# Will this change to a Trainium2 kernel pass its check?

The kernel runs 3 model parts in a row (bitnet, griffin, tinyllama) on the 8 cores of one Trainium2 chip. It is written with Tile and Bass and kept as a source tree under src/, which a build step joins into one file. The check builds it, runs it in the instruction-level simulator with the race detector on, and compares the outputs with a reference. The source before the change passes.

## The change

~~~diff
--- a/src/banks.py
+++ b/src/banks.py
@@ -1,10 +1,10 @@
 BANKS = {
     "turn": (0, 1, 2, 3, 4, 5, 6),
-    "kv": (7, 0),
-    "kvt": (1, 2, 3),
+    "kv": (7, 0, 1),
+    "vt": (2,),
     "spread": (4,),
     "angle": (5, 6),
-    "q": (7, 0, 1),
+    "q": (3, 0, 1),
     "kT": (2, 3, 4),
     "s": (4, 5, 6, 7, 0, 1),
     "pT": (2, 3),
--- a/src/bitnet/angles.py
+++ b/src/bitnet/angles.py
@@ -12,19 +12,18 @@
     for rows, tiles in ((slice(0, P), slice(0, 2)), (slice(0, 64), slice(2, 3))):
         k.nc.gpsimd.tensor_copy(angles[rows, :, tiles, 64:128], angles[rows, :, tiles, 0:64])
 def turn_angles(k, angles, rspread):
-    nc, tables = k.nc, {}
+    nc, tables = k.nc, []
     for i, name in enumerate(("cos", "sin")):
         ps = k.arena.half("angle")
         for t, (t0, n) in enumerate(TOKENS):
             transpose(k, ps[:, t0 : t0 + n], angles[:n, i, t, :])
-        q, keys = k.tile(f"b_{name}_q"), k.tile(f"b_{name}_k")
-        scale = k.scaled_sign[:] if i else SCALE
-        nc.vector.scalar_tensor_tensor(q[:], ps[:, 0:T], scale, rspread[:], op0=OP.mult, op1=OP.mult)
-        nc.vector.tensor_scalar(keys[:], ps[:, 0:T], k.consts.sign[:] if i else 1.0, None, op0=OP.mult)
-        tables[name] = (q[:], keys[:])
-    half = [k.tile(f"b_{n}_half") for n in ("cos", "sin")]
-    for out, n in zip(half, ("cos", "sin")):
-        at = k.rank_dve.at(k.rank_dve.half * HALF, HALF)
-        nc.vector.tensor_copy(out[:], tables[n][0][:, at])
-    return {"q": (tables["cos"][0], tables["sin"][0]), "k": (tables["cos"][1], tables["sin"][1]), "half": [t[:] for t in half]}
+        tables.append(k.tile(f"b_{name}_all"))
+        scale = k.scaled_sign[:] if i else SCALE**0.5
+        nc.vector.scalar_tensor_tensor(tables[i][:], ps[:, 0:T], scale, rspread[:], op0=OP.mult, op1=OP.mult)
+    return [t[:] for t in tables]
+def half_tables(k, tables):
+    half, at = [k.tile(f"b_{n}_half") for n in ("cos", "sin")], k.rank_dve.at(k.rank_dve.half * HALF, HALF)
+    for out, table in zip(half, tables):
+        k.nc.vector.tensor_copy(out[:], table[:, at])
+    return [t[:] for t in half]
 
--- a/src/bitnet/attend.py
+++ b/src/bitnet/attend.py
@@ -53,18 +53,23 @@
         k.nc.tensor.matmul(ps[:, first:width], values[r][:m], pT[:m, r, first:width], start=r == 0, stop=r == 2)
     evacuate(k, out[:], ps[:, 0:width], engine="act")
     return out
-def attend(k, ex, chunks, queries, keys, every, pair):
-    values = [[every[:, r, 1, 512:640] if i == 2 else pair[:, r, 1, :] for r in range(3)] for i in range(3)]
+def attend(k, ex, chunks, queries, keys, values, last_head):
+    keys, values = [keys, keys], [values, values]
     slots = [chunks[0][:], chunks[1][:], chunks[2][:].rearrange("p a (b t) -> p (a b) t", b=2)]
     p, pT = {}, {}
     banks = scores(k, 0, queries[0], keys[0])
+    values_of = lambda i: [values[i][:, r, :] for r in range(3)]
     for i in range(4):
         if i < 3:
             p[i] = rows(k, i, banks)
         if i < 2:
-            banks = scores(k, i + 1, queries[i + 1], keys[int(i == 1)])
+            banks = scores(k, i + 1, queries[i + 1], keys[i + 1])
         if i > 0:
-            ex.gather(slots[i - 1], mix(k, i - 1, pT[i - 1], values[i - 1])[:])
+            ex.gather(slots[i - 1], mix(k, i - 1, pT[i - 1], values_of(i - 1))[:])
         if i < 3:
             pT[i] = turn(k, i, p[i])
+        if i == 0:
+            made = last_head()
+            keys.append(made[0])
+            values.append(made[1])
 
--- a/src/bitnet/config.py
+++ b/src/bitnet/config.py
@@ -4,7 +4,7 @@
 D = 2560
 TILES = 20
 KV_HEADS = 5
-KV_SHARE = 80
+KV_SHARE = 16
 SCALE = 0.088388348
 TOKENS = token_tiles(T)
 HALF_TOKENS = token_tiles(HALF)
--- a/src/bitnet/embed.py
+++ b/src/bitnet/embed.py
@@ -7,7 +7,7 @@
     x = k.ins["bitnet_x"]
     tiles = [k.tile(f"b_x{t}") for t in range(3)]
     for tile, (t0, n) in zip(tiles, TOKENS):
-        k.stream.issue(tile, [(tile[:n, :], x[t0 : t0 + n, :])])
+        k.nc.scalar.dma_start(out=tile[:n, :], in_=x[t0 : t0 + n, :])
     gain = k.tile("b_gain_bf")
     k.nc.scalar.dma_start(out=gain[:], in_=k.ins["bitnet_g_a"].rearrange("(p k) -> p k", k=TILES))
     return tiles, gain
--- a/src/bitnet/layer.py
+++ b/src/bitnet/layer.py
@@ -1,56 +1,59 @@
 from src.bitnet import angles, attend, embed, ffn, qkv, wo
 from src.bitnet.config import D, SCALE
-from src.common.base import OP
+from src.common.base import OP, P
 from src.common.consts import Consts
 from src.common.exchange import exchange
 from src.common.handover import HandOver
 from src.common.kernel import Rank
 from src.common.norms import Rstd
 from src.common.warm import keep_warm, prepare
-from src.windows import AFTER_KEYS, AFTER_MIX, IN_BRANCHES, IN_UP, QUERY, START
+from src.windows import AFTER_MIX, IN_BRANCHES, IN_UP, START
 def load(k):
     x, gain = embed.load_input(k)
+    k.rank = Rank(k.nc.sync)
+    k.stream.window(START)
     k.rank_dve = Rank(k.nc.vector)
     k.consts = Consts(k)
     mask = attend.make_mask(k)
     prepare(k)
-    k.stream.window(START)
-    k.rank = Rank(k.nc.sync)
-    k.stream.window(QUERY)
     table = angles.load_angles(k)
     angles.double(k, table)
     return x, gain, table, mask
-def keys_and_values(k, x, gain):
+def turned_input(k, x, gain):
     k.sums = k.tile("b_ss")
     embed.squares(k, x, 0, "act")
     embed.squares(k, x, 1, "dve")
     hT = embed.turn_input(k, x, gain)
     embed.squares(k, x, 2, "act")
-    rstd = embed.norm(k)
-    raw = k.tile("b_kv_raw")
-    with exchange(k, [raw]) as ex:
-        turned = qkv.keys_values(k, hT, k.stream["b_wkv"])
-        qkv.send_keys_values(k, ex, turned, rstd, raw)
-    return hT, rstd, raw
-def query_heads(k, hT, rstd, table, mask):
+    return hT, embed.norm(k)
+def project(k, hT, rstd, table, mask):
+    w, gathered = k.stream, [k.tile(f"b_{n}4T") for n in "kv"]
+    keys = qkv.project_all(k, "kv", hT, w["b_wk"])
+    ps = qkv.project_all(k, "kv", hT, w["b_wv"])
+    vT = k.tile("b_vT")
+    k.nc.scalar.copy(vT[:], ps)
     k.scaled_sign = k.tile("b_scaled_sign")
-    k.nc.vector.tensor_scalar(k.scaled_sign[:], k.consts.sign[:], SCALE, None, op0=OP.mult)
+    k.nc.vector.tensor_scalar(k.scaled_sign[:], k.consts.sign[:], SCALE**0.5, None, op0=OP.mult)
     tables = angles.turn_angles(k, table, embed.spread_norm(k, rstd))
-    k.mask = attend.half_mask(k, mask)
-    half = k.tile("b_hT_half")
-    embed.take_half(k, half[:], hT)
+    with exchange(k, gathered) as ex:
+        share = slice(0, 2 * qkv.KV_SHARE)
+        qkv.send_last_head(k, ex, qkv.project_all(k, "kv", hT, w["b_w4"], share), gathered)
+    keys = qkv.rotate_keys(k, 0, keys, tables)
+    values = qkv.turn_values(k, 0, vT, rstd)
+    half_tables, k.mask, half = angles.half_tables(k, tables), attend.half_mask(k, mask), k.tile("b_hT_half")
     queries = []
     for i in range(3):
-        ps = qkv.project_query(k, i, half if i == 2 else hT, k.stream["b_wq"])
-        queries.append(qkv.rotate_query(k, i, ps, tables))
-    return queries, tables
-def attention(k, queries, tables, raw):
-    every = qkv.order_keys_values(k, raw)
-    pair = qkv.pair_heads(k, every)
-    keys = qkv.turn_keys(k, every, pair, tables)
+        if i == 2:
+            embed.take_half(k, half[:], hT)
+        ps = qkv.project_all(k, "q", half if i == 2 else hT, w["b_wq"], slice(i * P, (i + 1) * P))
+        queries.append(qkv.rotate_query(k, i, ps, half_tables if i == 2 else tables))
+    def last_head():
+        return qkv.rotate_keys(k, 1, gathered[0], tables, in_psum=False), qkv.turn_values(k, 1, gathered[1], rstd)
+    return queries, keys, values, last_head
+def attention(k, *projected):
     chunks = [k.tile(f"b_mix{i}") for i in range(3)]
     with exchange(k, chunks) as ex:
-        attend.attend(k, ex, chunks, queries, keys, every, pair)
+        attend.attend(k, ex, chunks, *projected)
     return chunks
 def feed_forward(k, x1, handover, meanwhile):
     w = k.stream
@@ -74,12 +77,10 @@
     return y, handover
 def run(k, after_keys, meanwhile):
     x, gain, table, mask = load(k)
-    hT, rstd, raw = keys_and_values(k, x, gain)
-    k.stream.window(AFTER_KEYS, raw[:, 0, :])
     own = embed.load_own_input(k)
     after_keys()
-    queries, tables = query_heads(k, hT, rstd, table, mask)
-    chunks = attention(k, queries, tables, raw)
+    hT, rstd = turned_input(k, x, gain)
+    chunks = attention(k, *project(k, hT, rstd, table, mask))
     k.stream.window(AFTER_MIX, chunks[2][:, 0, :])
     xT = embed.turn_own_input(k, *own)
     k.vectors.turn(k)
--- a/src/bitnet/plan.py
+++ b/src/bitnet/plan.py
@@ -1,4 +1,4 @@
-from src.bitnet.config import HALF, OWN, OWN_HIDDEN, REST_ROWS, T, TILES
+from src.bitnet.config import HALF, KV_SHARE, OWN, OWN_HIDDEN, REST_ROWS, T, TILES
 from src.common.base import BF, F32, P
 from src.common.norms import rstd_plan
 from src.common.stream import weight_plan
@@ -19,30 +19,30 @@
     ("b_xown", [P, 3, 256], BF, 0, 2),
     ("b_xshared", [P, 2, P], BF, 0, 2),
     ("b_ss", [P, 3], F32, 0, 0),
-    ("b_rstd", [P, 3], F32, 0, 1),
+    ("b_rstd", [P, 3], F32, 0, 2),
     ("b_rspread", [P, T], F32, 0, 1),
     ("b_rdiag", [P, T], F32, 0, 1),
     ("b_angles", [P, 2, 3, P], BF, 0, 1),
     ("b_scaled_sign", [P, 1], F32, 0, 1),
     ("b_hT", [P, TILES, T], BF, 0, 1),
     ("b_hT_half", [P, TILES, HALF], BF, 1, 1),
-    *[(f"b_{n}_{use}", [P, T], F32, 1, 1) for n in ("cos", "sin") for use in "qk"],
+    *[(f"b_{n}_all", [P, T], F32, 1, 2) for n in ("cos", "sin")],
     *[(f"b_{n}_half", [P, HALF], F32, 1, 1) for n in ("cos", "sin")],
-    ("b_wkv_0", [P, 2, TILES, 80], BF, 0, 1),
+    *[(f"b_w{n}_0", [P, TILES, P], BF, 0, 1) for n in "kv"],
+    ("b_w4_0", [P, TILES, 2 * KV_SHARE], BF, 0, 1),
     *weight_plan("b_wq", TILES, OWN, 4, 0, 1),
     *weight_plan("b_wo", TILES, OWN, 4, 0, 3),
     *ROWS,
     *[(f"b_xT{i}", [P, WIDTH[i]], BF, 2, 3) for i in THREE],
-    *[(f"b_kvT{i}", [P, T], BF, 1, 1) for i in range(2)],
-    ("b_kv_mine", [P, 3, 160], BF, 1, 1),
-    ("b_kv_raw", [P, 8, 480], BF, 1, 1),
-    ("b_kv", [P, 3, 2, 640], BF, 1, 2),
-    ("b_kv_pair", [P, 3, 2, P], BF, 1, 2),
+    ("b_vT", [P, T], BF, 1, 1),
+    ("b_kv4_mine", [2 * KV_SHARE, T], BF, 1, 1),
+    *[(f"b_{n}4T", [P, T], BF, 1, 2) for n in "kv"],
+    *[(f"b_v{i}", [P, 3, P], BF, 1, 2) for i in range(2)],
     ("b_mask", [P, 608], BF, 0, 1),
     ("b_mask_half", [P, 2, T], BF, 0, 2),
     *[(f"b_kT{i}", [P, T], BF, 1, 2) for i in range(2)],
     *[(f"b_qT{i}", [P, WIDTH[i]], BF, 1, 2) for i in THREE],
-    *[(f"b_rope_{n}{i}", [P, T], F32, 1, 1) for n in ("sw", "a", "b") for i in range(5)],
+    *[(f"b_rope_{n}{i}", [P, T], F32, 1, 2 if i == 1 else 1) for n in ("sw", "a", "b") for i in range(5)],
     *[(f"b_p{i}_{t}", [P, T], BF, 2, 2) for i in THREE for t in THREE],
     *[(f"b_pT{i}", [P, 3, WIDTH[i]], BF, 2, 2) for i in THREE],
     *[(f"b_stat{i}", [P, 3, 3], F32, 2, 2) for i in THREE],
--- a/src/bitnet/qkv.py
+++ b/src/bitnet/qkv.py
@@ -1,58 +1,33 @@
 from src.bitnet.config import KV_SHARE, T, TILES, TOKENS
 from src.common.base import P
-from src.common.exchange import reads_gathered
+from src.common.exchange import GATHER_ROWS
 from src.common.linear import project
 from src.common.rope import rotate
 from src.common.transpose import evacuate, transpose
-def keys_values(k, hT, weights):
-    banks, out = [k.arena.bank("kv") for _ in range(2)], []
-    for j in range(TILES):
-        for s, ps in enumerate(banks):
-            k.nc.tensor.matmul(ps[:KV_SHARE, 0:T], weights.tiles[0][:, s, j, :], hT[:, j, :], start=j == 0, stop=j == TILES - 1)
-    for s, ps in enumerate(banks):
-        out.append(k.tile(f"b_kvT{s}"))
-        evacuate(k, out[s][:KV_SHARE, :], ps[:KV_SHARE, 0:T], engine=("act", "dve")[s])
+def project_all(k, use, hT, weights, columns=slice(0, P)):
+    ps = k.arena.bank(use)[: columns.stop - columns.start, 0 : hT.shape[2]]
+    project(k, ps, weights, columns, [(j, hT[:, j, :]) for j in range(TILES)])
+    return ps
+def send_last_head(k, ex, ps, gathered):
+    mine = k.tile("b_kv4_mine")
+    evacuate(k, mine[:], ps, engine="act")
+    for i, out in enumerate(gathered):
+        ex.gather(out[:], mine[i * KV_SHARE : (i + 1) * KV_SHARE, :], GATHER_ROWS)
+def turn_values(k, i, vT, rstd):
+    out, ps = k.tile(f"b_v{i}"), k.arena.half("vt")
+    for t, (t0, n) in enumerate(TOKENS):
+        transpose(k, ps[:n, t * P : (t + 1) * P], vT[:, t0 : t0 + n])
+    for t, (t0, n) in enumerate(TOKENS):
+        evacuate(k, out[:n, t, :], ps[:n, t * P : (t + 1) * P], rstd[:n, t : t + 1], engine=("dve", "act", "dve")[t])
     return out
-def send_keys_values(k, ex, turned, rstd, raw):
-    mine = k.tile("b_kv_mine")
-    k.nc.gpsimd.memset(mine[64:128, 2, :], 0.0)
-    for t, (t0, n) in enumerate(TOKENS):
-        ps = k.arena.half("kvt")
-        for s in range(2):
-            transpose(k, ps[:n, s * KV_SHARE : (s + 1) * KV_SHARE], turned[s][:KV_SHARE, t0 : t0 + n])
-        evacuate(k, mine[:n, t, :], ps[:n, 0 : 2 * KV_SHARE], rstd[:n, t : t + 1], engine=("act", "dve", "act")[t])
-    ex.gather(raw[:], mine[:].rearrange("p t c -> p (t c)"))
-def order_keys_values(k, raw):
-    out = k.tile("b_kv")
-    view = raw[:].rearrange("p r (t s c) -> p t s r c", t=3, s=2)
-    engines = (k.nc.vector.tensor_copy, k.nc.scalar.copy, k.nc.gpsimd.tensor_copy)
-    for t in range(3):
-        for s in range(2):
-            copy = engines[(2 * t + s) % 3]
-            reads_gathered(k, copy(out[:, t, s, :].rearrange("p (r c) -> p r c", r=8), view[:, t, s]))
-    return out
-def pair_heads(k, every):
-    out = k.tile("b_kv_pair")
-    k.nc.vector.tensor_copy(out[:], every[:, :, :, k.rank_dve.shared(P)])
-    return out
-def turn_keys(k, every, pair, tables):
-    keys = []
-    for i in range(2):
-        ps = k.arena.half("kT")
-        for t, (t0, n) in enumerate(TOKENS):
-            src = pair[:n, t, 0, :] if i == 0 else every[:n, t, 0, 512:640]
-            transpose(k, ps[:, t0 : t0 + n], src)
-        keys.append(k.tile(f"b_kT{i}"))
-        rotate(k, keys[i][:], ps[:, 0:T], tables["k"], scratch(k, i))
-    return keys
 def scratch(k, i, width=T):
     return [k.tile(f"b_rope_{n}{i}")[:, 0:width] for n in ("sw", "a", "b")]
-def project_query(k, i, hT, weights):
-    ps = k.arena.bank("q")[:, 0 : hT.shape[2]]
-    project(k, ps, weights, slice(i * P, (i + 1) * P), [(j, hT[:, j, :]) for j in range(TILES)])
-    return ps
+def rotate_keys(k, i, keys, tables, in_psum=True):
+    out = k.tile(f"b_kT{i}")
+    rotate(k, out[:], keys, tables, scratch(k, i), in_psum)
+    return out
 def rotate_query(k, i, ps, tables):
     out = k.tile(f"b_qT{i}")
-    rotate(k, out[:], ps, tables["half" if i == 2 else "q"], scratch(k, 2 + i, ps.shape[1]))
+    rotate(k, out[:], ps, tables, scratch(k, 2 + i, ps.shape[1]))
     return out
 
--- a/src/bitnet/weights.py
+++ b/src/bitnet/weights.py
@@ -1,11 +1,14 @@
-from src.bitnet.config import OWN_HIDDEN, REST, REST_AT, SHARED, TILES, TWO
+from src.bitnet.config import KV_SHARE, OWN_HIDDEN, REST, REST_AT, SHARED, TILES, TWO
 from src.common.base import P
 from src.common.stream import by_rows
-def keys_values(k):
-    def pairs(tile):
-        names = ("bitnet_w_k", "bitnet_w_v")
-        return [(tile[:, s], k.ins[n].rearrange("(p k) c -> p k c", k=TILES)) for s, n in enumerate(names)]
-    return [pairs]
+def rows_of(k, weight, columns):
+    return k.ins[weight][:, columns].rearrange("(p k) c -> p k c", k=TILES)
+def pair_head(weight):
+    return lambda k: [lambda tile: [(tile[:], rows_of(k, weight, k.rank.shared(P)))]]
+def last_head(k):
+    columns = k.rank.own(KV_SHARE, 4 * P)
+    halves = (("bitnet_w_k", 0), ("bitnet_w_v", KV_SHARE))
+    return [lambda tile: [(tile[:, :, at : at + KV_SHARE], rows_of(k, n, columns)) for n, at in halves]]
 def own_columns(k, w):
     return [(0, w[:, k.rank.own(TWO)]), (TWO, w[:, k.rank.shared(P, SHARED)])]
 def model_columns(weight, parts, **how):
@@ -40,7 +43,9 @@
         return [full(i) for i in range(3)] + [rest]
     return load
 LOADS = [
-    ("b_wkv", keys_values),
+    ("b_wk", pair_head("bitnet_w_k")),
+    ("b_wv", pair_head("bitnet_w_v")),
+    ("b_w4", last_head),
     ("b_wq", model_columns("bitnet_w_q", 4, pattern="(p k) c -> p k c", k=TILES)),
     ("b_wo", model_columns("bitnet_w_o", 4)),
     ("b_wg", model_rows("bitnet_w_gate", 4)),
--- a/src/common/rope.py
+++ b/src/common/rope.py
@@ -1,10 +1,11 @@
-from src.common.base import AF, OP
-def rotate(k, out, in_, tables, scratch):
+from src.common.base import OP
+def rotate(k, out, in_, tables, scratch, in_psum=True):
     nc = k.nc
     cos, sin = tables
     swapped, a, b = scratch
-    nc.scalar.activation(swapped[0:64], in_[64:128], AF.Copy)
-    nc.scalar.activation(swapped[64:128], in_[0:64], AF.Copy)
+    copy = nc.scalar.copy if in_psum else nc.gpsimd.tensor_copy
+    copy(swapped[0:64], in_[64:128])
+    copy(swapped[64:128], in_[0:64])
     nc.vector.tensor_tensor(a, in_, cos, op=OP.mult)
     nc.gpsimd.tensor_tensor(b, swapped, sin, op=OP.mult)
     nc.vector.tensor_tensor(out, a, b, op=OP.add)
--- a/src/inputs.py
+++ b/src/inputs.py
@@ -5,7 +5,7 @@
 VECTOR_ROWS = 15
 def shard_spec() -> dict[str, tuple]:
     pairs, half = SHARD[:2], SHARD[2]
-    columns = [f"bitnet_{n}" for n in ("w_k", "w_v", "w_gate", "w_up")] + GRIFFIN_WEIGHTS
+    columns = [f"bitnet_{n}" for n in ("w_gate", "w_up")] + GRIFFIN_WEIGHTS
     return {
         **{n: (None, SHARD) for n in (*columns, "griffin_taps", "tinyllama_w_o")},
         **{n: (SHARD,) for n in (*GRIFFIN_VECTORS, "tinyllama_g_a")},
--- a/src/windows.py
+++ b/src/windows.py
@@ -1,11 +1,8 @@
 from src.common.base import BF, F32
-START, QUERY = 0, 1
-AFTER_KEYS, AFTER_MIX, IN_UP, IN_BRANCHES, IN_GATES, IN_UP2, IN_DOWN2, IN_PROJECT = range(2, 10)
+START, AFTER_MIX, IN_UP, IN_BRANCHES, IN_GATES, IN_UP2, IN_DOWN2, IN_PROJECT = range(8)
 WINDOWS = [
-    ["b_wkv"],
-    ["b_wq", "b_wo"],
-    ["b_wg"],
-    ["b_wu:2"],
+    ["b_wk", "b_wv", "b_w4", "b_wq", "b_wo", "b_wg:3"],
+    ["b_wg:2", "b_wu:2"],
     ["b_wu:3", "b_wd", "g_wu", "g_wy", "g_wo", "g_wr"],
     ["g_wi", "g_wg:2"],
     ["g_wg:2", "g_wup"],
@@ -13,5 +10,5 @@
     ["t_wk", "t_wv"],
     ["t_vp_raw", "t_wo"],
 ]
-LANDED = {n: BF for n in range(AFTER_KEYS, len(WINDOWS))} | {n: F32 for n in (IN_UP, IN_BRANCHES, IN_UP2)}
+LANDED = {n: BF for n in range(AFTER_MIX, len(WINDOWS))} | {n: F32 for n in (IN_UP, IN_BRANCHES, IN_UP2)}
 
~~~

## Review

In src/banks.py, "kv" now lists 7, 0, 1, "vt" lists 2, "q" lists 3, 0, 1. Which lines of src/ take banks by use, and where is the ring of a use defined?

~~~text
$ grep -rnE 'BANKS|arena|def (bank|half|tile|issue|window|gather|reads_gathered)\b' src
src/griffin/gates.py:38:    outputs = [Output(k.arena.bank("ri")[:, 0:T], w, c) for w in (wr, wi) for c in OWN_COLUMNS]
src/griffin/result.py:7:        ps = k.arena.half("y")
src/griffin/ffn.py:11:    outputs = [Output(k.arena.bank("go")[:, 0:T], weights, OWN_COLUMNS[i]) for i in range(2)]
src/griffin/ffn.py:29:        bank = k.arena.bank("gu")
src/griffin/ffn.py:50:    outputs = [Output(k.arena.bank("gd")[:, 0:T], weights, OWN_COLUMNS[i]) for i in range(2)]
src/griffin/branches.py:27:    outputs = [Output(k.arena.bank("uy")[:, 0:T], w, OWN_COLUMNS[i]) for w in (wu, wy) for i in range(2)]
src/schedule.py:1:from src.banks import BANKS
src/schedule.py:7:from src.common.arena import Arena
src/schedule.py:46:        k = Kernel(tc, ins, outs, Arena(sbuf, psum, PLAN, BANKS))
src/banks.py:1:BANKS = {
src/common/warm.py:9:    ps = k.arena.bank("warm")
src/common/arena.py:31:    def tile(self, name: str):
src/common/arena.py:34:    def bank(self, name: str, dtype=F32):
src/common/arena.py:39:    def half(self, name: str):
src/common/stream.py:22:    def issue(self, tile, pairs, reads=()):
src/common/stream.py:38:    def window(self, n, after=None):
src/common/vectors.py:26:        bank = k.arena.half("vec")
src/common/exchange.py:15:    def gather(self, dst, src, pattern=GATHER, **sizes):
src/common/exchange.py:40:def reads_gathered(k, inst):
src/common/norms.py:10:    ps = k.arena.bank("spread") if ps is None else ps
src/common/norms.py:19:    ps = k.arena.bank("sq")
src/common/norms.py:24:        ps, n = k.arena.bank("sq"), view.shape[1]
src/common/norms.py:34:        self.bank = k.arena.bank("tot")
src/common/kernel.py:16:    def __init__(self, tc, ins, outs, arena):
src/common/kernel.py:17:        self.tc, self.nc, self.ins, self.outs, self.arena = tc, tc.nc, ins, outs, arena
src/common/kernel.py:25:    def tile(self, name):
src/common/kernel.py:26:        return self.arena.tile(name)
src/tinyllama/angles.py:11:    ps = k.arena.bank("tangle")
src/tinyllama/cache.py:17:        ps = k.arena.half("kT")
src/tinyllama/attend.py:7:    ps = k.arena.half("qT")
src/tinyllama/attend.py:23:        ps = k.arena.bank("ts")
src/tinyllama/attend.py:46:        ps = k.arena.half("tp")
src/tinyllama/attend.py:55:    ps = k.arena.bank("tm")
src/tinyllama/wo.py:7:    out, ps = k.tile("t_x_tokens"), k.arena.half("tx")
src/tinyllama/wo.py:14:    ps, y, both = k.arena.bank("two"), k.tile("t_y"), k.tile("t_mix_both")
src/tinyllama/qkv.py:17:    nc, squares, ps, out = k.nc, k.tile("t_sq"), k.arena.bank("trs"), k.tile("t_rstd")
src/tinyllama/qkv.py:25:    ps = k.arena.bank(name)[:MINE, 0 : weights.tiles[0].shape[2]]
src/build.py:3:The modules import each other as usual, by full path: "from src.common.arena import place", "from src.common import arena".
src/bitnet/angles.py:17:        ps = k.arena.half("angle")
src/bitnet/result.py:9:        ps = k.arena.half("y")
(53 lines in all)
~~~

Bank and half of src/common/arena.py at lines 34 and 39 hand out PSUM, and tile at line 31 hands out SBUF by plan. How does the arena place tiles from the phases in src/bitnet/plan.py, and does it wait for a former owner of a bank?

~~~text
$ cat -n src/common/arena.py | sed -n '1,60p'
1	from src.common.base import BF, F32, P, size_of
2	LIMIT = 207 * 1024
3	BANK_BYTES = 2048
4	class Entry:
5	    def __init__(self, name, shape, dtype, born, dies):
6	        self.name, self.shape, self.dtype, self.born, self.dies = name, list(shape), dtype, born, dies
7	        size = size_of(dtype)
8	        for n in shape[1:]:
9	            size *= n
10	        self.size = -(-size // 32) * 32
11	        self.offset = None
12	def place(entries: list[Entry], limit: int = LIMIT) -> int:
13	    top, done = 0, []
14	    for e in sorted(entries, key=lambda e: (-e.size, e.born, e.name)):
15	        spot = 0
16	        for other in sorted((o for o in done if o.born <= e.dies and e.born <= o.dies), key=lambda o: o.offset):
17	            if other.offset - spot >= e.size:
18	                break
19	            spot = max(spot, other.offset + other.size)
20	        e.offset = spot
21	        done.append(e)
22	        top = max(top, spot + e.size)
23	    assert top <= limit, f"SBUF plan needs {top} bytes a partition, {limit} are there"
24	    return top
25	class Arena:
26	    def __init__(self, sbuf, psum, entries: list[tuple], banks: dict[str, tuple]):
27	        self.sbuf, self.psum, self.banks, self.uses = sbuf, psum, banks, {}
28	        self.entries = {e[0]: Entry(*e) for e in entries}
29	        assert len(self.entries) == len(entries), "two entries of one name"
30	        self.top = place(list(self.entries.values()))
31	    def tile(self, name: str):
32	        e = self.entries.pop(name)
33	        return self.sbuf.tile(e.shape, e.dtype, name=name, tag=name, offset=e.offset)
34	    def bank(self, name: str, dtype=F32):
35	        n = self.uses[name] = self.uses.get(name, -1) + 1
36	        bank = self.banks[name][n % len(self.banks[name])]
37	        shape = [P, BANK_BYTES // size_of(dtype)]
38	        return self.psum.tile(shape, dtype, name=f"{name}_{n}", tag=f"{name}_{bank}", offset=bank * BANK_BYTES)
39	    def half(self, name: str):
40	        return self.bank(name, BF)
41	def usage(entries) -> list[int]:
42	    return [sum(e.size for e in entries if e.born <= s <= e.dies) for s in range(14)]
~~~

Lines 14 to 38 show offsets placed from sizes and the phases born and dies, banks taken in turn by use. Those lines show no wait for a bank's former owner, so that stays open. The diff moves weights into START and x onto nc.scalar. How does src/common/stream.py issue, order and count the loads of a window?

~~~text
$ cat -n src/common/stream.py | sed -n '1,75p'
1	from src.common.base import BF, P
2	from src.common.exchange import reads_gathered
3	RING = 24
4	def weight_plan(name, tiles, columns, parts, born, dies):
5	    return [(f"{name}_{i}", [P, n, columns], BF, born, dies) for i, (_, n) in enumerate(cut(tiles, parts))]
6	def landed_plan(windows: dict):
7	    return [(f"landed{n}", [1, 8], dtype, 0, 99) for n, dtype in windows.items()]
8	def cut(tiles, parts):
9	    step = -(-tiles // parts)
10	    return [(first, min(step, tiles - first)) for first in range(0, tiles, step)]
11	class Weight:
12	    def __init__(self, tiles, step):
13	        self.tiles, self.step = tiles, step
14	    def __call__(self, tile, columns=slice(None)):
15	        return self.tiles[tile // self.step][:, tile % self.step, columns]
16	class Stream:
17	    def __init__(self, k, loads, windows):
18	        self.k, self.done, self.count = k, {}, 0
19	        self.sems = [k.tc.alloc_semaphore(f"stream{i}") for i in range(RING)]
20	        self.loads, self.windows = dict(loads), windows
21	        assert set(self.loads) == {n.partition(":")[0] for w in windows for n in w}
22	    def issue(self, tile, pairs, reads=()):
23	        k, sem = self.k, self.sems[self.count % RING]
24	        self.count += 1
25	        with k.tc.tile_critical(name=f"load{self.count}", done={(sem, 16 * len(pairs)): [t[:] for t in (tile, *reads)]}):
26	            for out, in_ in pairs:
27	                k.nc.sync.dma_start(out=out, in_=in_).then_inc(sem, 16)
28	    def load(self, item):
29	        name, _, count = item.partition(":")
30	        makers = self.loads[name](self.k)
31	        weight = self.done.setdefault(name, Weight([], 0))
32	        first = len(weight.tiles)
33	        for i in range(first, first + int(count) if count else len(makers)):
34	            tile = self.k.tile(f"{name}_{i}")
35	            self.issue(tile, makers[i](tile))
36	            weight.tiles.append(tile)
37	            weight.step = weight.tiles[0].shape[1]
38	    def window(self, n, after=None):
39	        if after is not None:
40	            tile = self.k.tile(f"landed{n}")
41	            reads_gathered(self.k, self.k.nc.sync.dma_start(out=tile[:], in_=after[0:1, 0:8]))
42	        for item in self.windows[n]:
43	            self.load(item)
44	    def __getitem__(self, name: str):
45	        return self.done[name]
46	def by_rows(pieces, parts, pattern="(k p) c -> p k c", **sizes):
47	    views = [(at, v.rearrange(pattern, **(sizes or dict(p=P))), v.shape[1]) for at, v in pieces]
48	    def part(first, n):
49	        return lambda tile: [(tile[:, :, at : at + width], v[:, first : first + n, :]) for at, v, width in views]
50	    return [part(first, n) for first, n in cut(views[0][1].shape[1], parts)]
51	def sliced(weight, parts):
52	    return lambda k: by_rows([(0, k.ins[weight][:, :])], parts)
53	def grouped(weight, group, parts):
54	    def load(k):
55	        view = k.ins[weight].rearrange("(r p i) c -> p r (i c)", p=P, i=group)
56	        ranks = view.shape[1]
57	        def part(first, n):
58	            return lambda tile: [(tile[:].rearrange("p (r i) c -> p r (i c)", i=group), view[:, first : first + n])]
59	        return [part(first, n) for first, n in cut(ranks, parts)]
60	    return load
~~~

Besides the loads, the diff makes send_last_head gather two tiles with GATHER_ROWS from partition slices of one tile, and drops reads_gathered from src/bitnet/qkv.py. How does src/common/exchange.py, listed at lines 15 and 40 by the grep, wait for receivers, count arrivals and order readers after the gather?

~~~text
$ cat -n src/common/exchange.py | sed -n '1,60p'
1	from contextlib import contextmanager
2	from concourse.replica_groups import get_cc_xor_peer_info
3	from concourse import mybir
4	from src.common.base import GROUP, RANKS
5	GATHER = "R p c -> S p R c"
6	GATHER_TOKENS = "R p t c -> S p t R c"
7	GATHER_ROWS = "R p c -> S (R p) c"
8	SENDS = "sends"
9	class Exchange:
10	    def __init__(self, k, cc):
11	        self.k, self.cc, self.used = k, cc, 0
12	    def _next(self):
13	        self.used += 1
14	        return self.cc.sems[self.used - 1]
15	    def gather(self, dst, src, pattern=GATHER, **sizes):
16	        sem = self._next()
17	        inc = self.cc.remote_dma_broadcast_einops(dst, src, remote_sem=sem, repeat=pattern, sizes=sizes or None)
18	        self.k.tc.add_to_no_dep_group(SENDS, self.cc.last_trigger.ins)
19	        self.cc.wait_inc(sem, inc, acquire=[dst])
20	    def to_first(self, whole, pairs):
21	        sem, pool = self._next(), [mybir.EngineType.Pool]
22	        for arm in self.k.tc.SwitchCoreId(pool):
23	            rank = arm.logical % RANKS
24	            if rank:
25	                to = get_cc_xor_peer_info(arm.logical, rank, node_id_4=arm.node_id_4)
26	                for slot, source in pairs:
27	                    self.cc.remote_dma(
28	                        slot(rank),
29	                        source,
30	                        remote_sem=sem,
31	                        pid=to.peer_pid,
32	                        routing_id=to.peer_routing_id,
33	                        dma_engine_mask=to.peer_dma_mask,
34	                    )
35	            else:
36	                self.cc.wait_entry_barrier(synchronizes=[whole])
37	                peers = (get_cc_xor_peer_info(arm.logical + r, r, node_id_4=arm.node_id_4) for r in range(1, RANKS))
38	                engines = sum(bin(peer.peer_dma_mask).count("1") for peer in peers)
39	                self.cc.wait_inc(sem, engines * len(pairs), acquire=[whole])
40	def reads_gathered(k, inst):
41	    k.tc.declare_no_dep(inst.ins, group=SENDS, reason="the arrivals cover the data")
42	    return inst
43	@contextmanager
44	def exchange(k, outs, gathers=None, stream=None):
45	    with k.tc.collective(replica_groups=GROUP, shared_outs=[o[:] for o in outs], sems=gathers or len(outs), stream=stream) as cc:
46	        yield Exchange(k, cc)
~~~

Lines 15 to 19 show one semaphore and one wait_inc per gather; stream.py lines 3 and 19 to 27 show a ring of 24 semaphores taken in turn, and the stream's loads on nc.sync. Hazards: START takes b_wg tiles early over live tiles, semaphore reuse, the longer sync queue, the dropped reads_gathered. Which births do the b_wg tiles have in src/bitnet/plan.py from the diff?

~~~text
$ cat -n src/bitnet/plan.py | sed -n '1,75p'
1	from src.bitnet.config import HALF, OWN, OWN_HIDDEN, REST_ROWS, T, TILES
2	from src.common.base import BF, F32, P
3	from src.common.norms import rstd_plan
4	from src.common.stream import weight_plan
5	THREE = range(3)
6	WIDTH = (T, T, HALF)
7	ROWS = [
8	    *[(f"b_wg_{i}", [P, 4, OWN_HIDDEN], BF, 0, 4) for i in range(5)],
9	    *[(f"b_wu_{i}", [P, 4, OWN_HIDDEN], BF, 0, 4) for i in range(5)],
10	    *[(f"b_wr_{i}", [P, 4, REST_ROWS], BF, 3, 4) for i in range(5)],
11	    *[(f"b_wd_{i}", [P, 8, OWN], BF, 1, 5) for i in THREE],
12	    ("b_wd_3", [P, 4, OWN], BF, 1, 5),
13	]
14	PLAN = [
15	    *[(f"b_x{t}", [P, 2560], BF, 0, 0) for t in THREE],
16	    *[(f"b_junk{t}", [P, 2560], BF, 0, 0) for t in THREE],
17	    ("b_gain_bf", [P, TILES], BF, 0, 0),
18	    ("b_gain", [P, TILES], F32, 0, 0),
19	    ("b_xown", [P, 3, 256], BF, 0, 2),
20	    ("b_xshared", [P, 2, P], BF, 0, 2),
21	    ("b_ss", [P, 3], F32, 0, 0),
22	    ("b_rstd", [P, 3], F32, 0, 1),
23	    ("b_rspread", [P, T], F32, 0, 1),
24	    ("b_rdiag", [P, T], F32, 0, 1),
25	    ("b_angles", [P, 2, 3, P], BF, 0, 1),
26	    ("b_scaled_sign", [P, 1], F32, 0, 1),
27	    ("b_hT", [P, TILES, T], BF, 0, 1),
28	    ("b_hT_half", [P, TILES, HALF], BF, 1, 1),
29	    *[(f"b_{n}_{use}", [P, T], F32, 1, 1) for n in ("cos", "sin") for use in "qk"],
30	    *[(f"b_{n}_half", [P, HALF], F32, 1, 1) for n in ("cos", "sin")],
31	    ("b_wkv_0", [P, 2, TILES, 80], BF, 0, 1),
32	    *weight_plan("b_wq", TILES, OWN, 4, 0, 1),
33	    *weight_plan("b_wo", TILES, OWN, 4, 0, 3),
34	    *ROWS,
35	    *[(f"b_xT{i}", [P, WIDTH[i]], BF, 2, 3) for i in THREE],
36	    *[(f"b_kvT{i}", [P, T], BF, 1, 1) for i in range(2)],
37	    ("b_kv_mine", [P, 3, 160], BF, 1, 1),
38	    ("b_kv_raw", [P, 8, 480], BF, 1, 1),
39	    ("b_kv", [P, 3, 2, 640], BF, 1, 2),
40	    ("b_kv_pair", [P, 3, 2, P], BF, 1, 2),
41	    ("b_mask", [P, 608], BF, 0, 1),
42	    ("b_mask_half", [P, 2, T], BF, 0, 2),
43	    *[(f"b_kT{i}", [P, T], BF, 1, 2) for i in range(2)],
44	    *[(f"b_qT{i}", [P, WIDTH[i]], BF, 1, 2) for i in THREE],
45	    *[(f"b_rope_{n}{i}", [P, T], F32, 1, 1) for n in ("sw", "a", "b") for i in range(5)],
46	    *[(f"b_p{i}_{t}", [P, T], BF, 2, 2) for i in THREE for t in THREE],
47	    *[(f"b_pT{i}", [P, 3, WIDTH[i]], BF, 2, 2) for i in THREE],
48	    *[(f"b_stat{i}", [P, 3, 3], F32, 2, 2) for i in THREE],
49	    *[(f"b_mix_mine{i}", [P, WIDTH[i]], BF, 2, 3) for i in THREE],
50	    *[(f"b_mix{i}", [P, 8, T], BF, 2, 3) for i in range(2)],
51	    ("b_mix2", [P, 4, T], BF, 2, 3),
52	    *[(f"b_mixh{i}", [P, 8, HALF], BF, 3, 3) for i in range(2)],
53	    ("b_mixh2", [P, 4, HALF], BF, 3, 3),
54	    *[(f"b_x1_{i}", [P, WIDTH[i]], F32, 3, 5) for i in THREE],
55	    *[(f"b_x1_mine{i}", [P, WIDTH[i]], BF, 3, 4) for i in THREE],
56	    *[(f"b_sq{i}", [P, WIDTH[i]], BF, 3, 3) for i in THREE],
57	    *[(f"b_x1g{i}", [P, 8, T], BF, 3, 4) for i in range(2)],
58	    ("b_x1g2", [P, 4, T], BF, 3, 4),
59	    ("b_row", [1, T], F32, 3, 4),
60	    ("b_rows", [8, T], F32, 3, 4),
61	    *rstd_plan("b_n2", T, 4, 4),
62	    *[(f"b_h_{n}{i}", [P, T], F32, 4, 4) for n in "abc" for i in range(4)],
63	    ("b_h_d3", [P, T], F32, 4, 4),
64	    *[(f"b_hid_mine{i}", [P, T], BF, 4, 5) for i in range(4)],
65	    *[(f"b_hid{i}", [P, 8, T], BF, 4, 5) for i in THREE],
66	    ("b_hid3", [P, 9, T], BF, 4, 5),
67	    *[(f"b_hidh{i}", [P, 8, HALF], BF, 5, 5) for i in THREE],
68	    ("b_hidh3", [P, 4, HALF], BF, 5, 5),
69	    *[(f"b_y{i}", [P, WIDTH[i]], BF, 5, 8) for i in THREE],
70	    ("b_y_mine", [P, 3, 256], BF, 6, 9),
71	    ("b_y_half", [P, 2, P], BF, 6, 9),
72	    ("b_y_all", [P, 8, 3, 256], BF, 6, 13),
73	    ("b_y_shared", [P, 8, 2, P], BF, 6, 13),
74	]
~~~

Lines 8 and 9 give b_wg and b_wu birth 0, so placement keeps early b_wg tiles from live tiles: that hazard is closed. Open are the release of the sender b_kv4_mine, the semaphore ring, arrivals and bank ownership. Where does lib/concourse define critical sections, broadcasts and wait_inc?

~~~text
$ grep -rnE 'def (tile_critical|remote_dma_broadcast_einops|remote_dma_broadcast|wait_inc|wait_entry_barrier|collective|add_to_no_dep_group|declare_no_dep|alloc_semaphore|_acquire\w*|__exit__|_trigger\w*|_overlap\w*)\b' lib/concourse
(library or docs, not printed)
~~~

The grep pointed to lib/concourse/tile.py lines 727, 952, 1200 and 2266, and to tile_rust.pyi line 849, for broadcasts, waits and critical sections. Before those: which lines of src/ issue loads, open windows, declare gathered reads, use GATHER_ROWS or evacuate, or define the rank slices and token sizes the diff calls?

~~~text
$ grep -rnE 'stream\.issue|after_keys|\.window\(|reads_gathered\(|GATHER_ROWS|exchange\(|def (own|shared|at|evacuate|transpose|token_tiles|rotate|project|run|spread_norm|norm|turn)\b|return (bass\.ds|slice)|HALF =|^T =|T =|rotate\(' src
src/griffin/config.py:2:T = 256
src/griffin/layer.py:9:def run(k, y0, handover, rates, conv, between, outs, send_piece, send_next):
src/griffin/layer.py:13:    with exchange(k, [*gathered, *outs]) as ex:
src/griffin/layer.py:18:    w.window(IN_GATES, gathered[1][:, 0, :])
src/griffin/layer.py:22:    with exchange(k, [*z, *outs]) as ex:
src/griffin/layer.py:27:    with exchange(k, [*handover.outs, *outs]) as ex:
src/griffin/layer.py:31:    w.window(IN_UP2, handover.rows)
src/griffin/layer.py:35:    with exchange(k, hidden) as ex:
src/griffin/layer.py:37:    w.window(IN_DOWN2, hidden[3][:, 0, :])
src/griffin/layer.py:40:    with exchange(k, [gathered]) as ex:
src/griffin/layer.py:43:    w.window(IN_PROJECT, gathered[:, 0, 0, :])
src/windows.py:3:AFTER_KEYS, AFTER_MIX, IN_UP, IN_BRANCHES, IN_GATES, IN_UP2, IN_DOWN2, IN_PROJECT = range(2, 10)
src/schedule.py:26:    def after_keys():
src/schedule.py:32:    y0, handover = bitnet.run(k, after_keys, before_up)
src/schedule.py:44:def run(tc, ins, outs):
src/common/transpose.py:2:def transpose(k, out, in_):
src/common/transpose.py:5:def evacuate(k, out, in_, scale=None, engine=None):
src/common/handover.py:2:from src.common.exchange import GATHER_ROWS
src/common/handover.py:25:        ex.gather(self.rows[:], self.row[:], GATHER_ROWS)
src/common/base.py:11:def token_tiles(count: int) -> list[tuple[int, int]]:
src/common/arena.py:2:LIMIT = 207 * 1024
src/common/gated.py:5:def run(k, name, jobs, activate, reads):
src/common/stream.py:41:            reads_gathered(self.k, self.k.nc.sync.dma_start(out=tile[:], in_=after[0:1, 0:8]))
src/common/rope.py:2:def rotate(k, out, in_, tables, scratch):
src/common/vectors.py:19:        k.stream.issue(self.rows, pairs)
src/common/vectors.py:21:        k.stream.issue(self.short, [(self.short[:], view)])
src/common/vectors.py:23:    def turn(self, k):
src/common/linear.py:12:                reads_gathered(k, inst)
src/common/linear.py:15:def project(k, view, weights, columns, sources):
src/common/exchange.py:7:GATHER_ROWS = "R p c -> S (R p) c"
src/common/exchange.py:40:def reads_gathered(k, inst):
src/common/exchange.py:44:def exchange(k, outs, gathers=None, stream=None):
src/common/norms.py:38:            reads_gathered(k, total)
src/common/kernel.py:8:    def own(self, width: int, base: int = 0):
src/common/kernel.py:11:    def at(value, width: int):
src/common/kernel.py:13:    def shared(self, width: int, base: int = 0):
src/tinyllama/angles.py:6:    k.stream.issue(row, [(row[:, i, at : at + 32], k.ins[name][:, :]) for i, name in enumerate(names) for at in (0, 32)])
src/tinyllama/config.py:6:PAST = 640
src/tinyllama/config.py:12:FIRST = 208
src/tinyllama/layer.py:4:def run(k, y1, gathered, blocks, tables, out, send_out, store_outs):
(80 lines in all)
~~~

The printed lines show GATHER_ROWS at exchange.py line 7 and handover.py line 25, and after_keys at schedule.py line 26; own-input loads, rank bodies and bitnet's T were not shown. The diff inserts last_head into the loop of attend: which banks, value rows and engines do scores, turn and mix use around it?

~~~text
$ cat -n src/bitnet/attend.py | sed -n '1,72p'
1	from src.bitnet.config import HALF, HALF_TOKENS, T, TOKENS
2	from src.common.base import OP, P
3	from src.common.consts import NEG
4	from src.common.softmax import exponentials, scale_rows
5	from src.common.transpose import evacuate, transpose
6	def make_mask(k):
7	    mask = k.tile("b_mask")
8	    k.nc.gpsimd.memset(mask[:], 0.0)
9	    k.nc.gpsimd.affine_select(mask[:], mask[:], pattern=[[-1, 608]], compare_op=OP.is_ge, fill=NEG, base=288, channel_multiplier=1)
10	    return mask
11	def half_mask(k, mask):
12	    out, rank = k.tile("b_mask_half"), k.rank_dve
13	    for t in range(2):
14	        k.nc.vector.tensor_copy(out[:, t, :], mask[:, rank.at(rank.other * HALF + P * (1 - t), T)])
15	    return out
16	def row_tiles(i):
17	    return [(t0, n, T) for t0, n in HALF_TOKENS] if i == 2 else [(t0, n, t0 + n) for t0, n in TOKENS]
18	def scores(k, i, qT, kT):
19	    nc, c, banks = k.nc, k.consts, []
20	    for t, (t0, n, keys) in enumerate(row_tiles(i)):
21	        ps = k.arena.bank("s")
22	        nc.tensor.matmul(ps[:n, 0:keys], qT[:, t0 : t0 + n], kT[:, 0:keys], start=True, stop=False)
23	        mask, at = (k.mask[:n, t, :], 0) if i == 2 else (c.causal[:n, :n], t0)
24	        nc.tensor.matmul(ps[:n, at:keys], c.ident[:n, :n], mask, start=False, stop=True)
25	        banks.append(ps)
26	    return banks
27	def rows(k, i, banks):
28	    stat, out, tiles = k.tile(f"b_stat{i}"), [], row_tiles(i)
29	    k.nc.gpsimd.memset(stat[:, 1, :], 1.0)
30	    for t, (t0, n, keys) in enumerate(tiles):
31	        p = k.tile(f"b_p{i}_{t}")
32	        exponentials(k, p[:n, 0:keys], banks[t][:n, 0:keys], stat[:n, 0, t : t + 1], stat[:n, 1, t : t + 1])
33	        out.append(p)
34	    k.nc.vector.reciprocal(stat[:, 2, :], stat[:, 1, :])
35	    for t, (_, n, keys) in enumerate(tiles):
36	        scale_rows(k, out[t][:n, 0:keys], stat[:n, 2, t : t + 1])
37	    return out
38	def turn(k, i, probabilities):
39	    out, width = k.tile(f"b_pT{i}"), HALF if i == 2 else T
40	    for r, (r0, m) in enumerate(TOKENS):
41	        ps, first = k.arena.half("pT"), 0 if i == 2 else r0
42	        for t, (t0, n, keys) in enumerate(row_tiles(i)):
43	            if keys > r0:
44	                transpose(k, ps[:m, t0 : t0 + n], probabilities[t][:n, r0 : r0 + m])
45	        evacuate(k, out[:m, r, first:width], ps[:m, first:width], engine=("act", "dve", "act")[r])
46	    return out
47	def mix(k, i, pT, values):
48	    out = k.tile(f"b_mix_mine{i}")
49	    width = out.shape[1]
50	    ps = k.arena.bank("mix")
51	    for r, (r0, m) in enumerate(TOKENS):
52	        first = 0 if i == 2 else r0
53	        k.nc.tensor.matmul(ps[:, first:width], values[r][:m], pT[:m, r, first:width], start=r == 0, stop=r == 2)
54	    evacuate(k, out[:], ps[:, 0:width], engine="act")
55	    return out
56	def attend(k, ex, chunks, queries, keys, every, pair):
57	    values = [[every[:, r, 1, 512:640] if i == 2 else pair[:, r, 1, :] for r in range(3)] for i in range(3)]
58	    slots = [chunks[0][:], chunks[1][:], chunks[2][:].rearrange("p a (b t) -> p (a b) t", b=2)]
59	    p, pT = {}, {}
60	    banks = scores(k, 0, queries[0], keys[0])
61	    for i in range(4):
62	        if i < 3:
63	            p[i] = rows(k, i, banks)
64	        if i < 2:
65	            banks = scores(k, i + 1, queries[i + 1], keys[int(i == 1)])
66	        if i > 0:
67	            ex.gather(slots[i - 1], mix(k, i - 1, pT[i - 1], values[i - 1])[:])
68	        if i < 3:
69	            pT[i] = turn(k, i, p[i])
~~~

The earlier grep pointed to lib/concourse/tile.py line 727 for wait_inc and 952 for the broadcast. When is the source b_kv4_mine free for a later tile, and does the broadcast accept a source of 16 partitions from partition 16?

~~~text
$ cat -n lib/concourse/tile.py | sed -n '952,1030p'
(library or docs, not printed)
~~~

Lines 952 to 1009 showed a broadcast into a declared shared output that carries its collective's token and, where it is that collective's first operation of a basic block, the wait for the entry barrier, and returns the increment to wait for; they did not show when the source is free or a partition limit. In tile.py at line 727, found by the earlier grep: what does wait_inc order for dst?

~~~text
$ cat -n lib/concourse/tile.py | sed -n '715,794p'
(library or docs, not printed)
~~~

Lines 727 to 782 answered for arrivals: later local reads and writes of acquire buffers wait for them; for a send without local_sem=, as in exchange.py line 17, the release of the source was not shown. Ring reuse and after_keys ordering stay open. In src/schedule.py, found at line 26, which loads does after_keys issue?

~~~text
$ cat -n src/schedule.py | sed -n '1,60p'
1	from src.banks import BANKS
2	from src.bitnet import layer as bitnet
3	from src.bitnet import result as out0
4	from src.bitnet import weights as bitnet_weights
5	from src.bitnet.plan import PLAN as BITNET
6	from src.common import consts, vectors, warm
7	from src.common.arena import Arena
8	from src.common.kernel import Kernel
9	from src.common.outputs import store_on_first
10	from src.common.stream import Stream, landed_plan
11	from src.griffin import branches, gates
12	from src.griffin import layer as griffin
13	from src.griffin import result as out1
14	from src.griffin import weights as griffin_weights
15	from src.griffin.plan import PLAN as GRIFFIN
16	from src.inputs import VECTOR_ROWS, load_vectors
17	from src.tinyllama import angles, cache, qkv
18	from src.tinyllama import layer as tinyllama
19	from src.tinyllama import weights as tinyllama_weights
20	from src.tinyllama.plan import PLAN as TINYLLAMA
21	from src.windows import LANDED, WINDOWS
22	PLAN = [*consts.PLAN, *warm.PLAN, *landed_plan(LANDED), *vectors.plan(VECTOR_ROWS), *BITNET, *GRIFFIN, *TINYLLAMA]
23	LOADS = [*bitnet_weights.LOADS, *griffin_weights.LOADS, *tinyllama_weights.LOADS]
24	def layers(k):
25	    made = {}
26	    def after_keys():
27	        k.vectors = load_vectors(k)
28	        made["angles"] = angles.load(k)
29	    def before_up():
30	        made["rates"], made["conv"] = gates.prepare(k), branches.prepare(k)
31	        made["angles"] = angles.spread(k, made["angles"])
32	    y0, handover = bitnet.run(k, after_keys, before_up)
33	    def while_u_travels():
34	        made["out0"] = out0.turn_output(k, y0)
35	        made["blocks"] = cache.query_blocks(k)
36	    all0, all1 = out0.tiles(k), k.tile("g_y_all")
37	    send0 = lambda ex, piece: out0.send(k, ex, all0, made["out0"], piece)
38	    send_x3 = lambda ex, gathered, y: qkv.send(k, ex, gathered, y)
39	    y1, x3 = griffin.run(k, y0, handover, made["rates"], made["conv"], while_u_travels, all0, send0, send_x3)
40	    turned = out1.turn_output(k, y1)
41	    send1 = lambda ex: out1.send(k, ex, all1, turned)
42	    store = lambda: store_on_first(k, [*out0.stores(k, *all0), *out1.stores(k, all1)])
43	    tinyllama.run(k, y1, x3, made["blocks"], made["angles"], all1, send1, store)
44	def run(tc, ins, outs):
45	    with tc.sbuf_pool(name="sbuf", bufs=1) as sbuf, tc.psum_pool(name="psum", bufs=1) as psum:
46	        k = Kernel(tc, ins, outs, Arena(sbuf, psum, PLAN, BANKS))
47	        with tc.manual_schedule():
48	            k.stream = Stream(k, LOADS, WINDOWS)
49	            layers(k)
~~~

Besides after_keys, the ring is open: stream.py line 25 issues each load in a critical section, tile_critical, which the grep placed at lib/concourse/tile_rust.pyi line 849. The diff shifts which of the 24 semaphores of stream.py each load takes: what does tile_critical order for its done counts, and for an earlier use of the same semaphore?

~~~text
$ cat -n lib/concourse/tile_rust.pyi | sed -n '849,925p'
(library or docs, not printed)
~~~

schedule.py line 45 sets bufs=1, line 47 manual_schedule, and lines 26 to 28 show after_keys loading vectors and angles; the stub at line 849 did not show what tile_critical orders on a reused semaphore. Open: birth phases of the vector and angle tiles, the source's release, ring reuse. Does the check pass the changed kernel?

## Verdict

1. The change loads one K/V head pair per core, gathers head 4 alone, rotates keys with scaled tables, and merges load windows.
2. Placement: arena.py lines 14 to 22 separate tiles by phase. plan.py line 8 gives b_wg birth 0, so its early load takes no live tile. The diff extends b_rstd, b_*_all and rope scratch 1 to phase 2, where last_head uses them.
3. Arrivals: order_keys_values declared its reads of the gathered keys and values with reads_gathered. The reads of b_k4T and b_v4T are undeclared; wait_inc acquires each tile (exchange.py line 19), so readers wait for the arrivals.
4. Values: sqrt(SCALE) in both query and key tables multiplies to SCALE; rstd reaches keys through rspread and values in turn_values. keys[2] and values[2] are appended at i = 0, before attend.py line 65 runs for i = 1.
5. Banks: vt takes bank 2, as pT does (attend.py line 41); last_head follows turn's evacuation. The lines read do not show how Tile orders a bank's owners, so this is open.
6. Open: after_keys (schedule.py lines 26 to 28) now precedes the reads of b_x. A vector or angle tile born in phase 1 could overlap b_x; those births were not read. This weighs most, but likely they are 0, as for b_xown.
7. Open: release of b_kv4_mine after its send, reuse of the 24 semaphores, and the total SBUF height. Each likely holds. Likely outcome: passes.

Forecast: passes.

## The check

~~~text
tile_stack_bitnet_griffin_tinyllama.py: 50 modules, 1783 lines
Relative error of output 0 in the simulator: 5.014e-03
Relative error of output 1 in the simulator: 6.482e-03
Relative error of output 2 in the simulator: 6.556e-03
1 passed
~~~

## What the pass rests on

The check passed: the changed kernel gives relative errors of 5.014e-03, 6.482e-03 and 6.556e-03, so the open hazards did not fire. The diff puts "vt" on bank 2 while attend.py line 65 fills score banks early. Which banks do "vt", "s", "pT" and "mix" name in src/banks.py now?

~~~text
$ grep -rnE '"(vt|s|pT|mix|kv|q|warm)"' src
src/banks.py:3:    "kv": (7, 0, 1),
src/banks.py:4:    "vt": (2,),
src/banks.py:7:    "q": (3, 0, 1),
src/banks.py:9:    "s": (4, 5, 6, 7, 0, 1),
src/banks.py:10:    "pT": (2, 3),
src/banks.py:11:    "mix": (6,),
src/banks.py:36:    "warm": (3, 2, 1, 0, 0, 2, 3, 3),
src/inputs.py:13:        **{f"tinyllama_{n}_past": (half, pairs, None, None) for n in "kv"},
src/common/warm.py:9:    ps = k.arena.bank("warm")
src/bitnet/layer.py:30:    w, gathered = k.stream, [k.tile(f"b_{n}4T") for n in "kv"]
src/bitnet/layer.py:31:    keys = qkv.project_all(k, "kv", hT, w["b_wk"])
src/bitnet/layer.py:32:    ps = qkv.project_all(k, "kv", hT, w["b_wv"])
src/bitnet/layer.py:40:        qkv.send_last_head(k, ex, qkv.project_all(k, "kv", hT, w["b_w4"], share), gathered)
src/bitnet/layer.py:48:        ps = qkv.project_all(k, "q", half if i == 2 else hT, w["b_wq"], slice(i * P, (i + 1) * P))
src/bitnet/plan.py:31:    *[(f"b_w{n}_0", [P, TILES, P], BF, 0, 1) for n in "kv"],
src/bitnet/plan.py:39:    *[(f"b_{n}4T", [P, T], BF, 1, 2) for n in "kv"],
src/bitnet/attend.py:21:        ps = k.arena.bank("s")
src/bitnet/attend.py:41:        ps, first = k.arena.half("pT"), 0 if i == 2 else r0
src/bitnet/attend.py:50:    ps = k.arena.bank("mix")
src/bitnet/qkv.py:17:    out, ps = k.tile(f"b_v{i}"), k.arena.half("vt")
~~~

Beside the bank numbers, arena.py line 38 tags a PSUM tile by use and bank, with an explicit offset, so tiles of two uses can meet in one bank. What do the pages in docs/ say about a tile that is placed with offset= over another one whose readers come later?

~~~text
$ grep -rnE 'offset=|released? .*(tile|slot)|waiting for tile slot|overlap.*tile|tile.*overlap' docs
(library or docs, not printed)
~~~

"vt" names bank 2, "pT" 2 and 3, "s" 4, 5, 6, 7, 0, 1, so scores(1) takes 7, 0, 1. The grep pointed to 02-tile.md line 48 under docs/trainium-docs/programming-models, which says overlapping tiles get waits. What becomes of a later read of the tile that was written over?

~~~text
$ cat -n docs/trainium-docs/programming-models/02-tile.md | sed -n '46,68p'
(library or docs, not printed)
~~~

02-tile.md line 48 answers: a tile's first write waits for the last use of tiles written earlier on its bytes. At last_head, banks 7, 0 and 1 hold scores(1), read by rows(1) one iteration later. Does the build fail if "vt" takes bank 7 in place of bank 2?

The choice of bank 2 for "vt" keeps turn_values(1), called from last_head at i = 0, off the score banks. By then scores(1) has written banks 7, 0 and 1, and rows(1) reads them one iteration later. On bank 7 the value transposes must wait for that last use, while the evacuation of token tile 1 on the act engine stands ahead of the exponentials of rows(1), likely on the same engine, under manual_schedule. Each would wait for the other, so Tile's scheduler should find a cycle at the build.

~~~diff
--- a/src/banks.py
+++ b/src/banks.py
@@ -1,7 +1,7 @@
 BANKS = {
     "turn": (0, 1, 2, 3, 4, 5, 6),
     "kv": (7, 0, 1),
-    "vt": (2,),
+    "vt": (7,),
     "spread": (4,),
     "angle": (5, 6),
     "q": (3, 0, 1),
~~~

Deadlock at the build is likely: Tile's scheduler should report that the "vt" tile on bank 7 waits for the release of the score tile of the second query, and the 8 cores should never run.

~~~text
tile_stack_bitnet_griffin_tinyllama.py: 50 modules, 1783 lines
E   concourse.bass_interp.DeadlockException: Deadlock detected!
E   Tile vt_1_649 (needed by I-650, InstMatmult from src/common/transpose.py:4) is waiting for a slot of tag 'vt_7' of pool 'psum' (bufs=1); live tiles on the bytes of that tag's free slots: s_3_617.
E   If tiles on the same bytes must be live at the same time, give one of them other bytes, for example with offset= or a larger ring window.
Core 0 deadlocked waiting for tile slot vt_1_649 (space=PSUM, bytes=262144, tag=Some("vt_7_psum_98")) in I-650
(cores stuck: [0]; every core's waits and its program are in check.log)
1 failed
~~~

## Why

The passing run isolates no single cause; the second run tests only the bank of "vt" in src/banks.py. In src/bitnet/attend.py, scores(1) takes banks 7, 0 and 1 at i = 0, before last_head is called, and rows(1) reads them at i = 1. last_head, defined in src/bitnet/layer.py, calls turn_values, whose "vt" tile lay on bank 2 in the version that passed. With "vt" on bank 7, Tile's scheduler stopped the build: vt_1_649 waited for a slot while s_3_617, a tile of scores(1), was live on its bytes. The gathers of b_k4T and b_v4T, the stream semaphores and the earlier after_keys were not isolated.

In these runs, the kernel passed where no other tile took a bank of scores written ahead before rows read them, and the build deadlocked where "vt" took bank 7 in between.

Read before the verdict: src/common/arena.py:1-60, src/common/stream.py:1-75, src/common/exchange.py:1-60, src/bitnet/plan.py:1-75, src/bitnet/attend.py:1-72, lib/concourse/tile.py:952-1030, lib/concourse/tile.py:715-794, src/schedule.py:1-60, lib/concourse/tile_rust.pyi:849-925.
